# Will this change to a Trainium2 kernel pass its check?

The kernel runs 3 model parts in a row (ast, sdxl, stablelm) on the 8 cores of one Trainium2 chip. It is written with Tile and Bass and kept as a source tree under src/, which a build step joins into one file. The check builds it, runs it in the instruction-level simulator with the race detector on, and compares the outputs with a reference. The source before the change passes.

## The change

~~~diff
--- a/src/ast/layer.py
+++ b/src/ast/layer.py
@@ -16,7 +16,7 @@
         x = p.x_in if i == 0 else p.x
         qkv(k, p, i, x, pieces, warm)
         p.ones = zero_row(k, p.Q)
-        attend(k, p, HEADS, window=(22, 31)[i], filler=constants if i == 1 else None)
+        attend(k, p, HEADS, window=(22, 31)[i], before=constants if i == 1 else None)
         if i == 1:
             sdxl.load_wide(k, ("b_o",))
         pieces = out(k, p, i)
--- a/src/common/arena.py
+++ b/src/common/arena.py
@@ -44,7 +44,7 @@
     mixn1=(30592, 384),
     scratch=(30976, 2304),
     KTc=(33280, 2560),
-    Vs=(18688, 2560),
+    Vs=(43520, 2560),
     Vc=(35840, 3840),
     sdxl_hT=(57600, 3840),
     mem=(62208, 4096),
--- a/src/common/attend.py
+++ b/src/common/attend.py
@@ -1,7 +1,7 @@
 from src.common.dims import ACTF, ALU, AXIS, BF16, HEAD, P, SCALE, UNIT
 from src.common.heads import mix_plan
 V_COLS = HEAD + 2
-def attend(k, p, heads, window, filler=None, gelu_next=True):
+def attend(k, p, heads, window, before=None, after=None):
     ex, nc = k.exchange, k.nc
     att = Attention(k, heads, p)
     k.stream.window(window, p.got["v"])
@@ -11,14 +11,16 @@
         ex.send("mix", mix_plan(heads, u, p.mixT, p.mix_in))
     ready_qk = [p.got["k"], p.got["q"], (k.pool, p.ones), (k.act, k.act.at)]
     ex.sent("mix").wait(nc.scalar, ex.sent("mix").at)
-    if filler:
-        filler()
-    k.warm(3 if filler else 10, k.arena.banks[7])
+    if before:
+        before()
+    k.warm(3 if before else 10, k.arena.banks[7])
     att.run(ready_qk, [p.got["v"]], after_unit)
     p.got["mix"] = ex.got("mix", 8 * heads.slots)
-    if gelu_next:
+    if after:
+        after()
+    else:
         nc.scalar.preload_act_table(ACTF.Gelu_apprx_tanh)
-    k.warm(8, k.arena.banks[5])
+        k.warm(8, k.arena.banks[5])
 class Attention:
     def __init__(self, k, heads, p):
         self.k, self.h = k, heads
--- a/src/sdxl/cross_attention.py
+++ b/src/sdxl/cross_attention.py
@@ -10,10 +10,8 @@
     nc, cols = k.nc, p.cols
     sources = [(p.x[:, a:z], tally, mark) for a, z, tally, mark in pieces]
     g, b = (lambda c: cols.get("g_c", c)), (lambda c: cols.get("b_c", c))
-    filler = lambda: memory.keys_values(k, p)
-    ready = layer_norm(k, p.x, sources, EPS, CHUNKS, g, b, k.arena.banks[6:8], on_act=3, filler=filler)
-    memory.send(k, p)
-    for tally, mark in ready:
+    filler = lambda: k.warm(10, k.arena.banks[5])
+    for tally, mark in layer_norm(k, p.x, sources, EPS, CHUNKS, g, b, k.arena.banks[6:8], on_act=3, filler=filler):
         tally.wait(nc.tensor, mark)
     for half, bank in enumerate(k.arena.banks[0:2]):
         w = k.stream.use(f"sdxl_cq{half}")
@@ -109,7 +107,6 @@
     k.pool.wait(nc.tensor, k.pool.at)
     queries(k, p, pieces)
     tally, mark = p.got["memory"]
-    k.stream.window(39, (tally, mark))
     tally.wait(nc.tensor, mark)
     spread = memory.spread_values(k, p)
     k.exchange.sent("mix").wait(nc.vector, k.exchange.sent("mix").at)
--- a/src/sdxl/layer.py
+++ b/src/sdxl/layer.py
@@ -11,7 +11,7 @@
     qkv(k, p, y0, pieces)
     p.ones = zero_row(k, p.Q)
     gather()
-    attend(k, p, HEADS, window=66, gelu_next=False)
+    attend(k, p, HEADS, window=58, before=lambda: memory.keys(k, p), after=lambda: memory.values(k, p))
     p.load_wide(k, ("b_co", "b_down"))
     memory.clear_q2(k, p)
     return out(k, p, y0)
--- a/src/sdxl/memory.py
+++ b/src/sdxl/memory.py
@@ -29,11 +29,8 @@
         k.act.tick(nc.scalar.copy(dst, out.rearrange("p (c m) -> p c m", c=8)))
         bank.give(k.act)
     p.memT_mark = k.act.at
-def keys_values(k, p):
+def keys(k, p):
     turn(k, p)
-    keys(k, p)
-    values(k, p)
-def keys(k, p):
     nc, bank = k.nc, k.arena.banks[4]
     w = k.stream.use("sdxl_ck")
     k.act.wait(nc.tensor, p.memT_mark)
@@ -60,9 +57,7 @@
     k.pe.wait(nc.scalar, m)
     k.act.tick(nc.scalar.copy(p.v_own[:], bank.ap[:, :OWN_KV]))
     bank.give(k.act)
-    p.v_own_mark = k.act.at
-def send(k, p):
-    k.act.wait(k.nc.gpsimd, p.v_own_mark)
+    k.act.wait(nc.gpsimd, k.act.at)
     k.exchange.send("memory", lambda me, to: key_moves(p, me) + value_moves(p, me))
     p.got["memory"] = k.exchange.got("memory", 8)
 def cuts(start, count, *steps):
--- a/src/sdxl/self_attention.py
+++ b/src/sdxl/self_attention.py
@@ -17,7 +17,7 @@
     )
     pieces = pieces + [(0, WIDTH - WRAP, *pieces[-1][2:])]
     share(k, p, norm, y0, pieces, lambda: k.warm(10, k.arena.banks[5]), buffer=p.h_pair, blocks=WRAP // 128)
-    k.stream.window(13, p.got["pair_a"])
+    k.stream.window(23, p.got["pair_a"])
     k.warm(9, k.arena.banks[5])
     for tally, mark in [*p.h_ready, p.got["pair_a"]]:
         tally.wait(k.nc.tensor, mark)
@@ -30,7 +30,7 @@
     k.dve.tick(nc.vector.tensor_tensor(p.xb[:, :WRAP], y0[:, :], bias[:, :WRAP], op=ALU.add))
     m = k.dve.tick(nc.vector.tensor_tensor(p.xb[:, WRAP:], y0[:, : WIDTH - WRAP], bias[:, WRAP:], op=ALU.add))
     tally, mark = p.got["mix"]
-    k.stream.window(26, (tally, mark))
+    k.stream.window(65, (tally, mark), p.got["memory"])
     tally.wait(nc.tensor, mark)
     ex.sent("y0").wait(nc.vector, ex.sent("y0").at)
     return project(k, p, "sdxl_o", p.mix_in, CHUNKS, PIECES, k.arena.banks[0:4], m)
~~~

## Review

The diff moves Vs from byte 18688 to 43520 in src/common/arena.py, so the first thing to settle is which tensors lie in the 2560 bytes from 43520. Which placements in the arena overlap that range, and how does the file assign addresses and lifetimes?

~~~text
$ cat -n src/common/arena.py | sed -n '1,80p'
1	from src.common.dims import BANK, BF16, F32, P
2	from src.common.tally import Slot
3	RING = 91 * 1024
4	KEPT = RING
5	KEPT_PLAN = dict(
6	    ident=(0, 256),
7	    cols=(256, 1024),
8	    wide=(1280, 9216),
9	    x=(10496, 5120),
10	    xb=(15616, 5120),
11	    xn=(20736, 2560),
12	    hT=(23296, 1920),
13	    mix_in=(25216, 1920),
14	    stats=(27136, 192),
15	    small=(27328, 64),
16	    nm2=(27392, 64),
17	    nmb=(27456, 64),
18	    recs=(27520, 64),
19	    onehot=(27584, 1024),
20	    nmc=(28608, 64),
21	    nmcT=(28672, 1152),
22	    kvc=(29824, 832),
23	    lm_tables=(30656, 512),
24	    lm_cos=(31168, 672),
25	    lm_sin=(31840, 672),
26	    lm_masks=(32512, 512),
27	    idle=(33024, 1024),
28	    lm_shift=(34048, 32),
29	    lm_bias=(34080, 32),
30	)
31	KEPT_BYTES = 34112
32	SHARED = KEPT + KEPT_BYTES
33	SHARED_PLAN = dict(
34	    qT=(0, 1920),
35	    kT=(1920, 1920),
36	    v=(3840, 2560),
37	    Q=(6400, 3840),
38	    K=(10240, 4608),
39	    V=(14848, 3840),
40	    PT0=(18688, 4608),
41	    PT1=(23296, 4608),
42	    mixT=(27904, 2304),
43	    mixn0=(30208, 384),
44	    mixn1=(30592, 384),
45	    scratch=(30976, 2304),
46	    KTc=(33280, 2560),
47	    Vs=(18688, 2560),
48	    Vc=(35840, 3840),
49	    sdxl_hT=(57600, 3840),
50	    mem=(62208, 4096),
51	    memT=(49920, 4096),
52	    q2=(21760, 3840),
53	    PTc=(39680, 3840),
54	    mix_tok=(27904, 2560),
55	    hT_all=(49920, 7680),
56	    sdxl_part=(21760, 7680),
57	    ast_hT=(39680, 2304),
58	    ast_hid=(41984, 4608),
59	    ast_part=(46592, 1536),
60	    ast_sums=(48128, 1536),
61	    sums_in=(39680, 10240),
62	    hid=(57600, 7680),
63	    act0=(65280, 768),
64	    act1=(66048, 768),
65	    lm_hT=(0, 7680),
66	    lm_xres=(12288, 1536),
67	    lm_mix_all=(13824, 10240),
68	    lm_q=(24064, 1344),
69	    lm_k=(25408, 1344),
70	    lm_t0=(26752, 1344),
71	    lm_t1=(28096, 1344),
72	    lm_spun0=(29440, 1344),
73	    lm_spun1=(30784, 1344),
74	    lm_Q=(32128, 2688),
75	    lm_K=(34816, 2688),
76	    lm_PT0=(37504, 1920),
77	    lm_PT1=(39424, 1920),
78	    lm_V=(41344, 1600),
79	    lm_mix=(42944, 1536),
80	    lm_mixT=(44480, 1280),
~~~

Vs now covers 43520 to 46080, begins where PTc ends (39680 plus 3840 is 43520), but, among the printed lines, lies inside ast_hid (41984 plus 4608) and sums_in (39680 plus 10240), and overlaps lm_mix (42944 plus 1536) and lm_mixT (44480 plus 1280). From the diff's hunks in src/sdxl/memory.py, which buffers, banks and waits do turn, keys and values use?

~~~text
$ cat -n src/sdxl/memory.py | sed -n '1,80p'
1	from src.common.dims import BF16, HEAD, P
2	from src.sdxl.config import CHUNKS, MEM, MEM_CHUNKS, OWN_KV
3	def constants(k, p):
4	    nc = k.nc
5	    def pool(emit):
6	        k.pool.wait(nc.gpsimd, k.pool.at)
7	        k.pool.tick(emit())
8	    pool(lambda: nc.gpsimd.memset(p.Vc[:, :, HEAD], 1.0))
9	    pool(lambda: nc.gpsimd.memset(p.nmcT[:], 0.0))
10	    pool(lambda: nc.gpsimd.tensor_copy(p.onehot[:], k.ident[:, 0:4].unsqueeze(2).to_broadcast([P, 4, P])))
11	def clear_q2(k, p):
12	    nc = k.nc
13	    k.pe.wait(nc.gpsimd, k.pe.at)
14	    for side, rows in ((0, slice(HEAD, P)), (1, slice(0, HEAD))):
15	        k.pool.wait(nc.gpsimd, k.pool.at)
16	        k.pool.tick(nc.gpsimd.memset(p.q2[rows, :, side, :], 0.0))
17	def turn(k, p):
18	    nc, banks = k.nc, k.arena.banks
19	    k.loaded("mem", nc.tensor)
20	    for h in range(2):
21	        bank = banks[4 + h]
22	        bank.claim(nc.tensor)
23	        out = bank.ap.bitcast(BF16)
24	        for j in range(8):
25	            c = 8 * h + j
26	            ins = nc.tensor.transpose(out[:, j * P : (j + 1) * P], p.mem[:, c * P : (c + 1) * P], k.ident[:])
27	        k.pe.wait(nc.scalar, k.pe.tick(ins))
28	        dst = p.memT[:, 8 * h : 8 * h + 8, :]
29	        k.act.tick(nc.scalar.copy(dst, out.rearrange("p (c m) -> p c m", c=8)))
30	        bank.give(k.act)
31	    p.memT_mark = k.act.at
32	def keys_values(k, p):
33	    turn(k, p)
34	    keys(k, p)
35	    values(k, p)
36	def keys(k, p):
37	    nc, bank = k.nc, k.arena.banks[4]
38	    w = k.stream.use("sdxl_ck")
39	    k.act.wait(nc.tensor, p.memT_mark)
40	    bank.claim(nc.tensor)
41	    for rows, col in ((P, 0), (OWN_KV - P, P)):
42	        for c in range(MEM_CHUNKS):
43	            ins = nc.tensor.matmul(
44	                bank.ap[:rows, col : col + MEM], lhsT=w[:, c, col : col + rows], rhs=p.memT[:, c, :], start=c == 0, stop=c == MEM_CHUNKS - 1
45	            )
46	    m = k.pe.tick(ins)
47	    k.stream.release("sdxl_ck", m)
48	    k.pe.wait(nc.scalar, m)
49	    k.act.tick(nc.scalar.copy(p.k_own[:, 0, :], bank.ap[:, :MEM]))
50	    k.act.tick(nc.scalar.copy(p.k_own[: OWN_KV - P, 1, :], bank.ap[: OWN_KV - P, MEM : 2 * MEM]))
51	    bank.give(k.act)
52	def values(k, p):
53	    nc, bank = k.nc, k.arena.banks[5]
54	    w = k.stream.use("sdxl_cv")
55	    bank.claim(nc.tensor)
56	    for c in range(MEM_CHUNKS):
57	        ins = nc.tensor.matmul(bank.ap[:, :OWN_KV], lhsT=p.memT[:, c, :], rhs=w[:, c, :], start=c == 0, stop=c == MEM_CHUNKS - 1)
58	    m = k.pe.tick(ins)
59	    k.stream.release("sdxl_cv", m)
60	    k.pe.wait(nc.scalar, m)
61	    k.act.tick(nc.scalar.copy(p.v_own[:], bank.ap[:, :OWN_KV]))
62	    bank.give(k.act)
63	    p.v_own_mark = k.act.at
64	def send(k, p):
65	    k.act.wait(k.nc.gpsimd, p.v_own_mark)
66	    k.exchange.send("memory", lambda me, to: key_moves(p, me) + value_moves(p, me))
67	    p.got["memory"] = k.exchange.got("memory", 8)
68	def cuts(start, count, *steps):
69	    edges = {0, count}
70	    for origin, step in steps:
71	        edges |= {e for e in range(1, count) if (start + e - origin) % step == 0}
72	    edges = sorted(edges)
73	    return [(a, b - a) for a, b in zip(edges, edges[1:])]
74	def key_moves(p, me):
75	    out, first = [], OWN_KV * me
76	    for s, n in cuts(first, OWN_KV, (0, P), (first, P)):
77	        g = first + s
78	        out.append((p.k_own[s % P : s % P + n, s // P, :], p.KTc[g % P : g % P + n, g // P, :]))
79	    return out
80	def value_moves(p, me):
~~~

The arena lines also placed memT at 49920, PT1 at 23296 and q2 at 21760. From the diff's hunks in src/common/attend.py, where do the before and after hooks sit relative to the Attention steps, and which banks and engines do those steps occupy?

~~~text
$ cat -n src/common/attend.py | sed -n '1,80p'
1	from src.common.dims import ACTF, ALU, AXIS, BF16, HEAD, P, SCALE, UNIT
2	from src.common.heads import mix_plan
3	V_COLS = HEAD + 2
4	def attend(k, p, heads, window, filler=None, gelu_next=True):
5	    ex, nc = k.exchange, k.nc
6	    att = Attention(k, heads, p)
7	    k.stream.window(window, p.got["v"])
8	    def after_unit(u):
9	        ex.drain("k", "q", "v")
10	        k.act.wait(nc.gpsimd, k.act.at)
11	        ex.send("mix", mix_plan(heads, u, p.mixT, p.mix_in))
12	    ready_qk = [p.got["k"], p.got["q"], (k.pool, p.ones), (k.act, k.act.at)]
13	    ex.sent("mix").wait(nc.scalar, ex.sent("mix").at)
14	    if filler:
15	        filler()
16	    k.warm(3 if filler else 10, k.arena.banks[7])
17	    att.run(ready_qk, [p.got["v"]], after_unit)
18	    p.got["mix"] = ex.got("mix", 8 * heads.slots)
19	    if gelu_next:
20	        nc.scalar.preload_act_table(ACTF.Gelu_apprx_tanh)
21	    k.warm(8, k.arena.banks[5])
22	class Attention:
23	    def __init__(self, k, heads, p):
24	        self.k, self.h = k, heads
25	        self.Q, self.K, self.V, self.mixT, self.PT, self.mixn = p.Q, p.K, p.V, p.mixT, p.PT, p.mixn
26	        b = k.arena.banks
27	        self.s_banks, self.t_banks, self.a_bank, self.r_bank = b[0:2], [b[2:4], b[4:6]], b[6], b[7]
28	        self.nm2, self.nmb, self.recs = p.maxima
29	        self.row_marks, self.t_marks, self.norm_marks = {}, {}, {}
30	    def run(self, ready_qk, ready_v, after_unit):
31	        nc = self.k.nc
32	        self.ready_v, self.after_unit = ready_v, after_unit
33	        for tally, mark in ready_qk:
34	            tally.wait(nc.tensor, mark)
35	        last = len(self.h.units) - 1
36	        steps = [(u, tb, half) for u in range(last + 1) for tb in range(3) for half in range(2)]
37	        def scores(n, warm=0):
38	            for s in steps[:n]:
39	                self.score(*s)
40	                self.k.warm(warm, self.a_bank, P)
41	            del steps[:n]
42	        scores(6, warm=1)
43	        self.row(0)
44	        scores(2)
45	        lag = None
46	        for u in range(last + 1):
47	            for j in range(3):
48	                self.probs(u, j)
49	                scores(1 if (u, j) > (0, 0) else 2)
50	                if lag is not None:
51	                    self.values(*lag)
52	                lag = (u, j)
53	                if j == 1 and u < last:
54	                    self.row(u + 1)
55	                if j == 2 and u > 0:
56	                    self.turn(u - 1)
57	                scores(1)
58	        self.values(*lag)
59	        self.turn(last)
60	    def score(self, u, tb, half):
61	        k, nc = self.k, self.k.nc
62	        slot, q0, _ = self.h.units[u]
63	        bank = self.s_banks[half]
64	        bank.claim(nc.tensor)
65	        q = self.Q[:, q0 + tb * P : q0 + (tb + 1) * P]
66	        m = k.pe.tick(nc.tensor.matmul(bank.ap[:, :UNIT], lhsT=q, rhs=self.K[:, slot, half * UNIT : (half + 1) * UNIT], start=True, stop=True))
67	        k.pe.wait(nc.vector, m)
68	        k.dve.tick(nc.vector.tensor_reduce(self.nm2[:, u % 2, tb, half : half + 1], bank.ap[:, :UNIT], axis=AXIS.X, op=ALU.max, negate=True))
69	        bank.give(k.dve)
70	        if (tb, half) == (2, 1):
71	            k.dve.wait(nc.vector, k.dve.at)
72	            if u >= 2:
73	                k.pe.wait(nc.vector, self.row_marks[u - 2][0])
74	            nm = self.nm2[:, u % 2]
75	            k.dve.tick(nc.vector.tensor_tensor(self.nmb[:, u % 2, 0:3], nm[:, :, 0], nm[:, :, 1], op=ALU.min))
76	            self.row_marks[u] = [None, k.dve.at]
77	    def row(self, u):
78	        k, nc = self.k, self.k.nc
79	        _, q0, _ = self.h.units[u]
80	        k.dve.wait(nc.tensor, self.row_marks[u][1])
~~~

The hooks sit as follows: before runs ahead of att.run at line 14 while turn uses banks 4 and 5 and keys bank 4; after follows att.run (line 17) and the p.got["mix"] line behind it, and k_own goes to KTc. Open hazards: Vs sharing with ast_hid or sums_in, memT over hT_all, send order on gpsimd, stream windows. From attend.py line 80 on, which banks and engines end att.run?

~~~text
$ cat -n src/common/attend.py | sed -n '77,150p'
77	    def row(self, u):
78	        k, nc = self.k, self.k.nc
79	        _, q0, _ = self.h.units[u]
80	        k.dve.wait(nc.tensor, self.row_marks[u][1])
81	        self.r_bank.claim(nc.tensor)
82	        out = self.r_bank.ap[HEAD : HEAD + 1]
83	        for tb in range(3):
84	            ins = nc.tensor.matmul(out[:, tb * P : (tb + 1) * P], lhsT=self.nmb[:, u % 2, tb : tb + 1], rhs=k.ident[:], start=True, stop=True)
85	        m = self.row_marks[u][0] = k.pe.tick(ins)
86	        k.pe.wait(nc.scalar, m)
87	        self.row_marks[u][1] = k.act.tick(nc.scalar.copy(self.Q[HEAD : HEAD + 1, q0 : q0 + UNIT], out[:, :UNIT]))
88	        self.r_bank.give(k.act)
89	    def probs(self, u, j):
90	        k, nc = self.k, self.k.nc
91	        slot, q0, _ = self.h.units[u]
92	        if j == 0:
93	            k.act.wait(nc.tensor, self.row_marks[u][1])
94	        pair = self.t_banks[(3 * u + j) % 2]
95	        for i, bank in enumerate(pair):
96	            bank.claim(nc.tensor)
97	            keys = self.K[:, slot, (2 * j + i) * P : (2 * j + i + 1) * P]
98	            ins = nc.tensor.matmul(bank.ap[:, :UNIT], lhsT=keys, rhs=self.Q[:, q0 : q0 + UNIT], start=True, stop=True)
99	        k.pe.wait(nc.scalar, k.pe.tick(ins))
100	        first = 2 + 2 * ((3 * u + j) % 2)
101	        src = k.arena.psum[:, first : first + 2, :UNIT]
102	        pt = self.PT[u % 2]
103	        if j == 0:
104	            pt.claim(nc.scalar)
105	        self.t_marks[u, j] = k.act.tick(nc.scalar.activation(pt.ap[:, 2 * j : 2 * j + 2, :], src, ACTF.Exp, scale=SCALE))
106	        for bank in pair:
107	            bank.give(k.act)
108	    def values(self, u, j):
109	        k, nc = self.k, self.k.nc
110	        slot, _, _ = self.h.units[u]
111	        if (u, j) == (0, 0):
112	            for tally, mark in self.ready_v:
113	                tally.wait(nc.tensor, mark)
114	        if j == 0:
115	            self.a_bank.claim(nc.tensor)
116	        k.act.wait(nc.tensor, self.t_marks[u, j])
117	        pt, n = self.PT[u % 2], HEAD + 1
118	        for c in (2 * j, 2 * j + 1):
119	            v = self.V[:, c, V_COLS * slot : V_COLS * slot + n]
120	            for tb in range(3):
121	                ins = nc.tensor.matmul(
122	                    self.a_bank.ap[:, tb * n : (tb + 1) * n],
123	                    lhsT=pt.ap[:, c, tb * P : (tb + 1) * P],
124	                    rhs=v,
125	                    start=(c, tb) == (0, 0),
126	                    stop=c == 5,
127	                    skip_group_check=True,
128	                )
129	        if j < 2:
130	            return
131	        k.pe.wait(nc.vector, k.pe.tick(ins))
132	        pt.give(k.pe)
133	        sums = self.a_bank.ap[:, : 3 * n].rearrange("t (b n) -> t b n", b=3)
134	        rec = self.recs[:, u % 2, 0:3]
135	        k.dve.wait(nc.vector, k.dve.tick(nc.vector.reciprocal(rec, sums[:, :, HEAD])))
136	        mixn = self.mixn[u % 2]
137	        mixn.claim(nc.vector)
138	        k.dve.tick(nc.vector.tensor_tensor(mixn.ap, sums[:, :, :HEAD], rec.unsqueeze(2).to_broadcast([P, 3, HEAD]), op=ALU.mult))
139	        self.a_bank.give(k.dve)
140	        self.norm_marks[u] = k.dve.at
141	    def turn(self, u):
142	        k, nc = self.k, self.k.nc
143	        slot, q0, _ = self.h.units[u]
144	        rows = self.h.mix_rows(slot)
145	        k.dve.wait(nc.tensor, self.norm_marks[u])
146	        self.r_bank.claim(nc.tensor)
147	        out, mixn = self.r_bank.ap.bitcast(BF16)[rows], self.mixn[u % 2]
148	        for tb in range(3):
149	            ins = nc.tensor.transpose(out[:, tb * P : (tb + 1) * P], mixn.ap[:, tb, :], k.ident[:])
150	        k.pe.wait(nc.scalar, k.pe.tick(ins))
~~~

In src/sdxl/memory.py, line 66 sends key_moves and value_moves, and the listing stopped at line 80, where value_moves begins. Which tile do the peers write, which tile does spread_values read, and what waits separate them?

~~~text
$ cat -n src/sdxl/memory.py | sed -n '80,130p'
80	def value_moves(p, me):
81	    return [(p.v_own[:], p.Vs[:, OWN_KV * me : OWN_KV * (me + 1)])]
82	def spread_values(k, p):
83	    tally, mark = p.got["memory"]
84	    tally.wait(k.nc.vector, mark)
85	    return k.dve.tick(k.nc.vector.tensor_copy(p.Vc[:, :, :HEAD], p.Vs[:].rearrange("m (h e) -> m h e", e=HEAD)))
~~~

Lines 81 to 85 of src/sdxl/memory.py show that peers write Vs and that spread_values reads it after the memory semaphore. The Vs bytes at the receiver decide the remote write. Where in src/ are Vs, KTc, k_own, v_own, memT, h_pair, hT_all, sums_in and ast_hid bound or used?

~~~text
$ grep -rnE '\bVs\b|KTc|k_own|v_own|memT|h_pair|hT_all|sums_in|ast_hid|\.mem\b|"mem"|\bVc\b|PTc|y0_|kvc' src
src/sdxl/self_attention.py:19:    share(k, p, norm, y0, pieces, lambda: k.warm(10, k.arena.banks[5]), buffer=p.h_pair, blocks=WRAP // 128)
src/sdxl/mlp.py:61:    moves = [(p.part[q : q + n, chunk, :], p.sums_in[row : row + n, slot, :]) for row, n, chunk, q in runs]
src/sdxl/mlp.py:78:            rhs = p.sums_in[:, slot, part] if slot else p.part[:OWN, 0, part]
src/sdxl/plan.py:32:        self.h_pair, self.h_pair_read = a.shared("sdxl_hT", [P, 2, CHUNKS, OWN], BF16), None
src/sdxl/plan.py:38:        self.mem = a.shared("mem", [MEM, MEM_CHUNKS * P], BF16)
src/sdxl/plan.py:39:        self.memT = a.shared("memT", [P, MEM_CHUNKS, MEM], BF16)
src/sdxl/plan.py:40:        self.k_own = a.kept("kvc", [P, 2, MEM], BF16, tag="k_own")
src/sdxl/plan.py:41:        self.v_own = a.put("v_own", [MEM, OWN_KV], BF16, KEPT + KEPT_PLAN["kvc"][0] + 512)
src/sdxl/plan.py:42:        self.KTc = a.shared("KTc", [P, CHUNKS, MEM], BF16)
src/sdxl/plan.py:43:        self.Vs = a.shared("Vs", [MEM, WIDTH], BF16)
src/sdxl/plan.py:44:        self.Vc = a.shared("Vc", [MEM, 2 * CHUNKS, HEAD + 2], BF16)
src/sdxl/plan.py:49:        self.PTc = a.shared("PTc", [P, 2 * CHUNKS, OWN], BF16)
src/sdxl/plan.py:52:        self.hT_all = a.shared("hT_all", [P, 4, CHUNKS, OWN], BF16)
src/sdxl/plan.py:56:        self.sums_in = a.shared("sums_in", [OWN, 4, WIDTH], BF16)
src/sdxl/plan.py:64:            Side("mem", lambda: k.side("mem", self.mem[:], k.ins["sdxl_mem"][:, :]), 4096),
src/sdxl/memory.py:8:    pool(lambda: nc.gpsimd.memset(p.Vc[:, :, HEAD], 1.0))
src/sdxl/memory.py:19:    k.loaded("mem", nc.tensor)
src/sdxl/memory.py:26:            ins = nc.tensor.transpose(out[:, j * P : (j + 1) * P], p.mem[:, c * P : (c + 1) * P], k.ident[:])
src/sdxl/memory.py:28:        dst = p.memT[:, 8 * h : 8 * h + 8, :]
src/sdxl/memory.py:31:    p.memT_mark = k.act.at
src/sdxl/memory.py:39:    k.act.wait(nc.tensor, p.memT_mark)
src/sdxl/memory.py:44:                bank.ap[:rows, col : col + MEM], lhsT=w[:, c, col : col + rows], rhs=p.memT[:, c, :], start=c == 0, stop=c == MEM_CHUNKS - 1
src/sdxl/memory.py:49:    k.act.tick(nc.scalar.copy(p.k_own[:, 0, :], bank.ap[:, :MEM]))
src/sdxl/memory.py:50:    k.act.tick(nc.scalar.copy(p.k_own[: OWN_KV - P, 1, :], bank.ap[: OWN_KV - P, MEM : 2 * MEM]))
src/sdxl/memory.py:57:        ins = nc.tensor.matmul(bank.ap[:, :OWN_KV], lhsT=p.memT[:, c, :], rhs=w[:, c, :], start=c == 0, stop=c == MEM_CHUNKS - 1)
src/sdxl/memory.py:61:    k.act.tick(nc.scalar.copy(p.v_own[:], bank.ap[:, :OWN_KV]))
src/sdxl/memory.py:63:    p.v_own_mark = k.act.at
src/sdxl/memory.py:65:    k.act.wait(k.nc.gpsimd, p.v_own_mark)
src/sdxl/memory.py:78:        out.append((p.k_own[s % P : s % P + n, s // P, :], p.KTc[g % P : g % P + n, g // P, :]))
src/sdxl/memory.py:81:    return [(p.v_own[:], p.Vs[:, OWN_KV * me : OWN_KV * (me + 1)])]
src/sdxl/memory.py:85:    return k.dve.tick(k.nc.vector.tensor_copy(p.Vc[:, :, :HEAD], p.Vs[:].rearrange("m (h e) -> m h e", e=HEAD)))
src/sdxl/cross_attention.py:38:        ins = nc.tensor.matmul(bank.ap[:OWN, j * MEM : (j + 1) * MEM], lhsT=p.q2[:, pair, side, :], rhs=p.KTc[:, pair, :], start=True, stop=True)
src/sdxl/cross_attention.py:68:            nc.tensor.matmul(out, lhsT=p.KTc[:, pair, :], rhs=p.q2[:, pair].rearrange("p s n -> p (s n)"), start=True, stop=False)
src/sdxl/cross_attention.py:71:        dst = p.PTc[:, 2 * first + 4 * half : 2 * first + 4 * half + 4, :].rearrange("p h n -> p (h n)")
src/sdxl/cross_attention.py:85:            ins = nc.tensor.matmul(bank.ap[:OWN, j * V_COLS : (j + 1) * V_COLS], lhsT=p.PTc[:, h, :], rhs=p.Vc[:, h, :V_COLS], start=True, stop=True)
src/schedule.py:20:    y0_all = nc.dram_tensor("y0_all", [TOKENS, 768], BF16)
src/schedule.py:47:    with section(k, "sdxl_attention", apart=(y0_all,), late=lambda: hand_over(k, y0_all, "y0", ranks=(0,))):
src/schedule.py:48:        pieces = sdxl.attention(k, s, a.y0, pieces, a.x_mark, lambda: ast.gather(k, a, y0_all))
src/schedule.py:49:    store(tc, outs[0], y0_all)
src/common/arena.py:22:    kvc=(29824, 832),
(67 lines in all)
~~~

The diff also renumbers stream windows (66 to 58, 26 to 65, 13 to 23, 39 dropped) and adds an extra argument. Where is the stream defined, which order do sdxl_ck, sdxl_cv, sdxl_o and sdxl_cq take in it, and what windows exist?

~~~text
$ grep -rnE 'class Stream|def window|\.window\(|window=|sdxl_c[kvqo]|sdxl_o|def use|def release|class Exchange|def send|def got|def drain|def sent|def preload|def warm' src
src/sdxl/self_attention.py:20:    k.stream.window(13, p.got["pair_a"])
src/sdxl/self_attention.py:33:    k.stream.window(26, (tally, mark))
src/sdxl/self_attention.py:36:    return project(k, p, "sdxl_o", p.mix_in, CHUNKS, PIECES, k.arena.banks[0:4], m)
src/sdxl/layer.py:14:    attend(k, p, HEADS, window=66, gelu_next=False)
src/sdxl/mlp.py:32:    k.stream.window(17, (k.pe, k.pe.at))
src/sdxl/mlp.py:59:def send_slot(k, p, slot):
src/sdxl/mlp.py:68:    k.stream.window(9, *got.values())
src/sdxl/memory.py:38:    w = k.stream.use("sdxl_ck")
src/sdxl/memory.py:47:    k.stream.release("sdxl_ck", m)
src/sdxl/memory.py:54:    w = k.stream.use("sdxl_cv")
src/sdxl/memory.py:59:    k.stream.release("sdxl_cv", m)
src/sdxl/memory.py:64:def send(k, p):
src/sdxl/cross_attention.py:19:        w = k.stream.use(f"sdxl_cq{half}")
src/sdxl/cross_attention.py:24:        k.stream.release(f"sdxl_cq{half}", m)
src/sdxl/cross_attention.py:112:    k.stream.window(39, (tally, mark))
src/sdxl/cross_attention.py:117:    def warm(n):
src/sdxl/cross_attention.py:144:    return project(k, p, "sdxl_co", p.mix_in, CHUNKS, PIECES, k.arena.banks[0:4], xb_mark)
src/schedule.py:27:        k.stream.window(2)
src/schedule.py:29:        k.stream.window(10)
src/schedule.py:35:        def warm():
src/schedule.py:41:            k.stream.window(8, h_arrived)
src/schedule.py:66:    at = [e.name for e in weights].index("sdxl_o0")
src/common/core.py:23:    def warm(self, n, bank, cols=512):
src/common/stream.py:22:class Stream:
src/common/stream.py:34:    def use(self, name, eng=None):
src/common/stream.py:42:    def release(self, name, mark=None):
src/common/stream.py:44:    def window(self, kilobytes, *after):
src/common/mlp.py:46:            k.stream.window(c.windows[got], (tally, mark))
src/common/exchange.py:6:class Exchange:
src/common/exchange.py:14:    def sent(self, name):
src/common/exchange.py:18:    def send(self, name, plan, distances=range(CORES), ends=None):
src/common/exchange.py:68:    def got(self, name, senders):
src/common/exchange.py:70:    def drain(self, *names):
src/common/attend.py:7:    k.stream.window(window, p.got["v"])
src/ast/layer.py:19:        attend(k, p, HEADS, window=(22, 31)[i], filler=constants if i == 1 else None)
src/ast/attention.py:34:    k.stream.window(13, (tally, mark))
src/stablelm/inputs.py:19:    k.stream.window(40, *p.got["lm_h"])
src/stablelm/attention.py:81:    def warm(h, n):
~~~

The first grep bound Vs, KTc, k_own and v_own in src/sdxl/plan.py lines 32 to 56, and v_own at kvc plus 512; the second showed where sdxl_ck, sdxl_cv and sdxl_o are used before the change, and the windows; their order in the stream was not shown. In which order does plan.py list the weights and tiles, and how does it load mem?

~~~text
$ cat -n src/sdxl/plan.py | sed -n '12,88p'
12	def memory_weights(k):
13	    return [Entry(f"sdxl_{key}", rows(k.ins[f"sdxl_w_{key}"], 0, MEM_CHUNKS), MEM_CHUNKS, OWN_KV) for key in ("ck", "cv")]
14	def weights(k):
15	    out = [HalfEntry(f"sdxl_{key}", k.ins[f"sdxl_w_{key}"], CHUNKS, HEADS) for key in ("k", "q", "v")]
16	    for key in ("o", "cq", "co"):
17	        out += halves(k, key)
18	    for i in range(2):
19	        for key in ("gate", "up"):
20	            out.append(Entry(f"sdxl_{key}{i}", rows(k.ins[f"sdxl_w_{key}"], 0, CHUNKS, 640 * i, 640), CHUNKS, 640))
21	    out += [Entry(f"sdxl_down{i}", rows(k.ins["sdxl_w_down"], 5 * i, 5), 5, WIDTH) for i in range(2)]
22	    return out
23	class Plan:
24	    def __init__(self, k, ast):
25	        a = k.arena
26	        self.got = ast.got
27	        self.cols = self.columns(k)
28	        self.x = a.kept("x", [OWN, WIDTH], F32, tag="sdxl_x")
29	        self.xb = a.kept("xb", [OWN, WIDTH], F32, tag="sdxl_xb")
30	        self.y1 = a.kept("x", [OWN, WIDTH], BF16, tag="sdxl_y1")
31	        self.wide = a.kept("wide", [OWN, len(WIDE_KEYS), WIDTH], BF16, tag="sdxl_wide")
32	        self.h_pair, self.h_pair_read = a.shared("sdxl_hT", [P, 2, CHUNKS, OWN], BF16), None
33	        self.qT, self.kT = (a.shared(n, [P, CHUNKS // 2, 2 * OWN], BF16, tag=f"sdxl_{n}") for n in ("qT", "kT"))
34	        self.v = a.shared("v", [OWN, 2, WIDTH // 2], BF16, tag="sdxl_v")
35	        self.Q, self.K, self.V, self.PT, self.mixn, self.mix_in = ast.Q, ast.K, ast.V, ast.PT, ast.mixn, ast.mix_in
36	        self.maxima = ast.maxima
37	        self.mixT = a.shared("mixT", [P, 3 * UNIT], BF16, tag="sdxl_mixT")
38	        self.mem = a.shared("mem", [MEM, MEM_CHUNKS * P], BF16)
39	        self.memT = a.shared("memT", [P, MEM_CHUNKS, MEM], BF16)
40	        self.k_own = a.kept("kvc", [P, 2, MEM], BF16, tag="k_own")
41	        self.v_own = a.put("v_own", [MEM, OWN_KV], BF16, KEPT + KEPT_PLAN["kvc"][0] + 512)
42	        self.KTc = a.shared("KTc", [P, CHUNKS, MEM], BF16)
43	        self.Vs = a.shared("Vs", [MEM, WIDTH], BF16)
44	        self.Vc = a.shared("Vc", [MEM, 2 * CHUNKS, HEAD + 2], BF16)
45	        self.onehot = a.kept("onehot", [P, 4, P], BF16)
46	        self.q2 = a.shared("q2", [P, CHUNKS, 2, OWN], BF16)
47	        self.nmc = a.kept("nmc", [OWN, 2 * CHUNKS], BF16)
48	        self.nmcT = a.kept("nmcT", [P, 3, 2 * OWN], BF16)
49	        self.PTc = a.shared("PTc", [P, 2 * CHUNKS, OWN], BF16)
50	        self.mix_tok = a.shared("mix_tok", [OWN, 2 * CHUNKS, HEAD], BF16)
51	        self.rec = a.kept("stats", [OWN, 2 * CHUNKS], F32, tag="sdxl_rec")
52	        self.hT_all = a.shared("hT_all", [P, 4, CHUNKS, OWN], BF16)
53	        self.acts = [Slot(a.shared(f"act{i}", [P, UNIT], BF16)[:]) for i in range(2)]
54	        self.hid = a.shared("hid", [P, OWN_BLOCKS, 4 * OWN], BF16)
55	        self.part = a.shared("sdxl_part", [P, 3, WIDTH], BF16)
56	        self.sums_in = a.shared("sums_in", [OWN, 4, WIDTH], BF16)
57	    def wide_of(self, key):
58	        return self.wide[:, WIDE_KEYS.index(key), :]
59	    def columns(self, k):
60	        parts = [(key, k.ins[f"sdxl_{key}"][:]) for key in COLUMN_KEYS]
61	        return Columns(k, "sdxl", KEPT + KEPT_PLAN["cols"][0] + 480, parts, SHARED + SHARED_PLAN["scratch"][0] + 256)
62	    def memory_items(self, k):
63	        return [
64	            Side("mem", lambda: k.side("mem", self.mem[:], k.ins["sdxl_mem"][:, :]), 4096),
65	            *memory_weights(k),
66	        ]
67	    def load_wide(self, k, keys):
68	        k.dve.wait(k.nc.sync, k.dve.at)
69	        for key in keys:
70	            k.side(f"sdxl_{key}", self.wide_of(key), k.ins[f"sdxl_{key}"][:].partition_broadcast(OWN))
~~~

plan.py line 62 gathers mem, sdxl_ck and sdxl_cv as memory_items, separate from weights, and did not show where they enter the stream; the grep showed src/schedule.py line 66 indexing sdxl_o0. Does schedule.py put ck and cv ahead of sdxl_o0, and which section runs just before, and what joins it to the SDXL section?

~~~text
$ cat -n src/schedule.py | sed -n '14,78p'
14	from src.stablelm import plan as lm_plan
15	from src.stablelm.config import BLOCKS
16	def run(tc, ins, outs):
17	    nc = tc.nc
18	    k = Core(tc, ins, outs)
19	    k.norm = NormBuffers(k)
20	    y0_all = nc.dram_tensor("y0_all", [TOKENS, 768], BF16)
21	    y1_all = nc.dram_tensor("y1_all", [TOKENS, 1280], BF16)
22	    a = ast_plan.Plan(k)
23	    s = sdxl_plan.Plan(k, a)
24	    q = lm_plan.Plan(k, s)
25	    with section(k, "ast"):
26	        k.stream.add(stream_order(k, a, s, q))
27	        k.stream.window(2)
28	        a.cols.load(nc.sync)
29	        k.stream.window(10)
30	        q.load_table(k)
31	        k.start_warm()
32	        identity(k)
33	        k.norm.start(k)
34	        memory.constants(k, s)
35	        def warm():
36	            k.warm(10, k.arena.banks[5])
37	        def constants():
38	            s.cols.turn(k.arena.banks[5])
39	            lm_plan.constants(k, q, *k.arena.banks[4:6])
40	        def more_loads(h_arrived):
41	            k.stream.window(8, h_arrived)
42	            s.cols.load(nc.sync)
43	            q.cols.load(nc.sync)
44	            q.load_angles(k)
45	        a.more_loads = more_loads
46	        pieces = ast.run(k, a, warm, constants, s)
47	    with section(k, "sdxl_attention", apart=(y0_all,), late=lambda: hand_over(k, y0_all, "y0", ranks=(0,))):
48	        pieces = sdxl.attention(k, s, a.y0, pieces, a.x_mark, lambda: ast.gather(k, a, y0_all))
49	    store(tc, outs[0], y0_all)
50	    with section(k, "sdxl"):
51	        pieces = sdxl.rest(k, s, pieces, lambda: lm.clear(k, q))
52	    with section(k, "lm_norm", apart=(y1_all,), late=lambda: hand_over(k, y1_all, "y1", ranks=(0,), eng=nc.sync)):
53	        lm.norm(k, q, pieces)
54	        sdxl.gather(k, s, y1_all)
55	    store(tc, outs[1], y1_all)
56	    with section(k, "lm", apart=q.rows):
57	        lm.rest(k, q)
58	        for t in range(3):
59	            hand_over(k, q.rows[t], f"lm_y{t}", ranks=(0,))
60	        k.exchange.drain()
61	    for (first, n), rows in zip(BLOCKS, q.rows):
62	        store(tc, outs[2][first : first + n, :], rows)
63	    print("loads outside the windows:", k.stream.late)
64	def stream_order(k, a, s, q):
65	    weights = sdxl_plan.weights(k)
66	    at = [e.name for e in weights].index("sdxl_o0")
67	    return a.items(k) + weights[:at] + s.memory_items(k) + weights[at:] + lm_plan.weights(k)
68	def store(tc, out, src):
69	    for arm in tc.SwitchCoreId([mybir.EngineType.SP]):
70	        if rank_of(arm) == 0:
71	            tc.nc.sync.dma_start(out=out[:, :], in_=src[: out.shape[0], :])
~~~

schedule.py line 67 puts memory_items ahead of sdxl_o0, so ck and cv keep their place in the list. The open point is whether a load in a window must wait for a release that comes later. How does src/common/stream.py, named by the earlier grep, issue loads in window, use and release?

~~~text
$ cat -n src/common/stream.py | sed -n '1,80p'
1	from src.common.arena import RING
2	from src.common.chip import ARMS, rank_of
3	from src.common.dims import HEAD, P
4	from src.common.tally import Tally
5	STEP = 3200
6	AHEAD = 4
7	class Entry:
8	    def __init__(self, name, src, chunks, cols):
9	        self.name, self.src, self.chunks, self.cols = name, src, chunks, cols
10	        self.bytes = 2 * chunks * cols
11	        self.offset = self.ap = None
12	        self.marks = []
13	        self.freed = None
14	class HalfEntry(Entry):
15	    def __init__(self, name, w, chunks, heads):
16	        self.w, self.widths = w, [n * HEAD for _, n in heads.runs[0]]
17	        self.firsts = [[first * HEAD for first, _ in half] for half in heads.runs]
18	        super().__init__(name, None, chunks, sum(self.widths))
19	class Side:
20	    def __init__(self, name, emit, size):
21	        self.name, self.emit, self.bytes = name, emit, size
22	class Stream:
23	    def __init__(self, k):
24	        self.k, self.nc, self.eng = k, k.nc, k.nc.sync
25	        self.sems = [Tally(k.tc, f"load{i}") for i in range(2 * AHEAD)]
26	        self.queue, self.resident, self.by_name, self.late = [], [], {}, []
27	        self.head = 0
28	        self.steps = []
29	    def add(self, items):
30	        self.queue += items
31	        for e in items:
32	            assert e.name not in self.by_name, e.name
33	            self.by_name[e.name] = e
34	    def use(self, name, eng=None):
35	        e = self.by_name[name]
36	        while e.ap is None:
37	            self.late.append(self.queue[0].name)
38	            assert self._next(), f"{name}: the ring is too small for this order"
39	        for tally, mark in e.marks:
40	            tally.wait(eng or self.nc.tensor, mark)
41	        return e.ap
42	    def release(self, name, mark=None):
43	        self.by_name[name].freed = self.k.pe.at if mark is None else mark
44	    def window(self, kilobytes, *after):
45	        left = 1024 * kilobytes
46	        while self.queue and self.queue[0].bytes <= left:
47	            size = self.queue[0].bytes
48	            for tally, mark in after:
49	                tally.wait(self.eng, mark)
50	            if not self._next():
51	                return
52	            left -= size
53	    def _next(self):
54	        e = self.queue[0]
55	        if isinstance(e, Side):
56	            self.queue.pop(0)
57	            e.emit()
58	            return True
59	        at = self.head if self.head + e.bytes <= RING else 0
60	        over = [r for r in self.resident if r.offset < at + e.bytes and r.offset + r.bytes > at]
61	        if any(r.freed is None for r in over):
62	            return False
63	        self.queue.pop(0)
64	        for r in over:
65	            self.k.pe.wait(self.eng, r.freed)
66	        self.resident = [r for r in self.resident if r not in over] + [e]
67	        e.offset = at
68	        flat = self.k.arena.ring[:, at // 2 : at // 2 + e.bytes // 2]
69	        e.ap = flat.rearrange("p (c m) -> p c m", c=e.chunks)
70	        step = max(1, STEP // (2 * e.cols))
71	        for c in range(0, e.chunks, step):
72	            part = slice(c, min(c + step, e.chunks))
73	            if isinstance(e, HalfEntry):
74	                self._step(lambda rank: self._half(e, part, rank % 2), by_rank=True, loads=2)
75	            else:
76	                self._step(lambda rank: [(e.ap[:, part], e.src[:, part])])
77	        e.marks = self.steps[-AHEAD:]
78	        self.head = at + e.bytes
79	        return True
80	    def _half(self, e, part, half):
~~~

stream.py showed that _next waits for PE release marks already recorded at emission, and a window stops when an unreleased resident entry overlaps the place needed, so ring releases bring no forward wait; window also makes the load queue wait for the marks passed to it. Still open is the memory exchange. In src/common/exchange.py, does send wait for peers, are semaphores cleared, and what do got, sent and drain count?

~~~text
$ cat -n src/common/exchange.py | sed -n '1,80p'
1	from concourse import bass
2	from src.common.chip import ARMS, ENGINES, FAR, NEAR, place_of, rank_of
3	from src.common.dims import CORES
4	from src.common.tally import Tally
5	PORTS = 32
6	class Exchange:
7	    def __init__(self, k):
8	        self.k, self.nc = k, k.nc
9	        self.arrivals, self.departures = {}, {}
10	    def arrived(self, name):
11	        if name not in self.arrivals:
12	            self.arrivals[name] = Tally(self.k.tc, f"arrived_{name}")
13	        return self.arrivals[name]
14	    def sent(self, name):
15	        if name not in self.departures:
16	            self.departures[name] = Tally(self.k.tc, f"sent_{name}")
17	        return self.departures[name]
18	    def send(self, name, plan, distances=range(CORES), ends=None):
19	        ends = ends or (lambda d: name)
20	        for d in distances:
21	            self.arrived(ends(d))
22	        counts, idle = set(), []
23	        for arm in self.nc.gpsimd.switch_core_id(n=ARMS):
24	            me = rank_of(arm)
25	            transfers = []
26	            for mask, group in ((NEAR, range(0, 4)), (FAR, range(4, 8))):
27	                pieces = []
28	                for d in distances:
29	                    if d not in group:
30	                        continue
31	                    moves = plan(me, me ^ d)
32	                    end = dict(write_sem=self.arrived(ends(d)).sem, **place_of(arm, me ^ d))
33	                    moves = [m for src, dst in moves for m in cut(src, dst)]
34	                    if mask == FAR:
35	                        moves = moves[len(moves) // 2 :] + moves[: len(moves) // 2]
36	                    pieces += [([src], [bass.Dst(dst, **end)]) for src, dst in moves]
37	                if pieces:
38	                    transfers.append(bass.RemoteDMATransfer(dma_engine_mask=mask, pieces=pieces))
39	            if transfers:
40	                self.nc.gpsimd.remote_dma_fused(transfers, local_sem=self.sent(name).sem)
41	                counts.add(ENGINES * len(transfers))
42	            else:
43	                idle.append(rank_of(arm))
44	        assert len(counts) == 1, (name, counts)
45	        if idle:
46	            for arm in self.nc.gpsimd.switch_core_id(n=ARMS):
47	                if rank_of(arm) in idle:
48	                    self.nc.gpsimd.sem_inc(self.sent(name).sem, max(counts))
49	        self.sent(name).expect(counts.pop())
50	    def spread(self, name, src, slot):
51	        self.send(name, lambda me, to: [(src, slot(me))], distances=(2, 4, 6, 1), ends=lambda d: f"{name}{d}")
52	        for arm in self.nc.vector.switch_core_id(n=ARMS):
53	            self.nc.vector.tensor_copy(slot(rank_of(arm)), src).then_inc(self.k.dve.sem, 1)
54	        self.k.dve.expect(1)
55	        marks = [(self.k.dve, self.k.dve.at), self.got(f"{name}1", 1)]
56	        for d in (2, 4, 6):
57	            tally, mark = self.got(f"{name}{d}", 1)
58	            marks.append((tally, mark))
59	            tally.wait(self.nc.gpsimd, mark)
60	            self.send(f"{name}_on", lambda me, to, d=d: [(slot(me ^ d), slot(me ^ d))], distances=(1,))
61	        return marks + [self.got(f"{name}_on", 3)]
62	    def reached(self, eng, marks, halfway):
63	        tally, mark = marks[2]
64	        tally.wait(eng, mark)
65	        halfway()
66	        for tally, mark in marks:
67	            tally.wait(eng, mark)
68	    def got(self, name, senders):
69	        return self.arrived(name), self.arrived(name).expect(ENGINES * senders)
70	    def drain(self, *names):
71	        for name, tally in self.departures.items():
72	            if not names or name in names:
73	                tally.wait(self.nc.gpsimd, tally.at)
74	def cut(src, dst):
75	    side = dst if "SB" in str(dst.space) else src
76	    first, n = side.start_partition(), side.shape[0]
77	    edges = [0] + [e for e in range(1, n) if (first + e) % PORTS == 0] + [n]
78	    return [(src[a:z], dst[a:z]) for a, z in zip(edges, edges[1:])]
~~~

exchange.py showed that send has no wait of its own for peers, that each name has its own arrival tally, and that no clear occurs in these lines. The earlier load of mem (62208 plus 4096, over act0 and act1) after pair_a is still open. In src/sdxl/self_attention.py, a diff hunk, what precedes pair_a and the q, k, v sends?

~~~text
$ cat -n src/sdxl/self_attention.py | sed -n '1,60p'
1	from src.common.dims import ALU
2	from src.common.mlp import Norm, share
3	from src.common.qkv import Split, kqv
4	from src.common.residual import project
5	from src.sdxl.config import CHUNKS, EPS, HEADS, PIECES, WIDTH
6	WRAP = 768
7	def qkv(k, p, y0, pieces):
8	    cols = p.cols
9	    norm = Norm(
10	        CHUNKS,
11	        EPS,
12	        lambda c: cols.get("g_a", c),
13	        lambda c: cols.get("b_a", c),
14	        on_act=3,
15	        groups=(((0, 1), "pair_a"),),
16	        targets=lambda b: [b, b + 6] if b < 4 else [b],
17	    )
18	    pieces = pieces + [(0, WIDTH - WRAP, *pieces[-1][2:])]
19	    share(k, p, norm, y0, pieces, lambda: k.warm(10, k.arena.banks[5]), buffer=p.h_pair, blocks=WRAP // 128)
20	    k.stream.window(13, p.got["pair_a"])
21	    k.warm(9, k.arena.banks[5])
22	    for tally, mark in [*p.h_ready, p.got["pair_a"]]:
23	        tally.wait(k.nc.tensor, mark)
24	    kqv(k, p, Split("sdxl", HEADS, CHUNKS, blocks=(2, 2, 1), pieces=((0, 320), (320, 320))))
25	def out(k, p, y0):
26	    nc, ex = k.nc, k.exchange
27	    bias = p.wide_of("b_o")
28	    k.loaded("sdxl_b_o", nc.vector)
29	    k.dve.wait(nc.vector, p.x_mark)
30	    k.dve.tick(nc.vector.tensor_tensor(p.xb[:, :WRAP], y0[:, :], bias[:, :WRAP], op=ALU.add))
31	    m = k.dve.tick(nc.vector.tensor_tensor(p.xb[:, WRAP:], y0[:, : WIDTH - WRAP], bias[:, WRAP:], op=ALU.add))
32	    tally, mark = p.got["mix"]
33	    k.stream.window(26, (tally, mark))
34	    tally.wait(nc.tensor, mark)
35	    ex.sent("y0").wait(nc.vector, ex.sent("y0").at)
36	    return project(k, p, "sdxl_o", p.mix_in, CHUNKS, PIECES, k.arena.banks[0:4], m)
~~~

self_attention.py answered in part: share takes norm, y0 and pieces, pair_a is waited for on the load queue before the window, and PE waits for it before kqv; the sends themselves were not shown. Closed on read lines: Vs against attention tiles, memory counts, ring order. Still open in part: AST reads of ast_hid. Does the check find any race there?

## Verdict

1. Change: keys runs before att.run, values and the memory send after it; Vs moves to 43520; two load windows grow (13 to 23, 26 to 65), one shrinks (66 to 58) and one (39) is dropped.
2. Peer writes: exchange.send has no wait for the receiver (exchange.py 18-49), so a fast core can write Vs and KTc while a slow one is in att.run. Formerly the send came in cross-attention. At 18688, Vs would have hit PT0. Now Vs is 43520-46080 and KTc 33280-35840; Q, K, V, PT0, PT1, mixT and mixn end by 30976, and PTc ends at 43520.
3. Vs overlaps ast_hid and sums_in. The sender has awaited v (attend.py 111-113), likely from every core after its AST layers; sums_in likely follows cross-attention. Neither chain was read in full.
4. memT starts at 49920, clear of attention tiles; hT_all comes later. mem covers act0 and the first 256 bytes of act1, and its load likely follows pair_a; this stays open but small.
5. Source: values copies v_own on ACT, then gpsimd waits for k.act.at, which covers k_own too. Banks 4 and 5 are claimed and given.
6. Streams: ck and cv precede sdxl_o0 (schedule.py 67); _next waits for recorded releases, else stops. The window of 65 waits for memory after each core has issued its send, so no cycle is seen.
7. Counts: memory has its own tally and one send.
8. The heaviest risk, early writes into Vs, comes out safe by placement: passes.

Forecast: passes.

## The check

~~~text
tile_stack_ast_sdxl_stablelm.py: 38 modules, 2179 lines
Relative error of output 0 in the simulator: 3.789e-03
Relative error of output 1 in the simulator: 4.636e-03
Relative error of output 2 in the simulator: 4.814e-03
1 passed
~~~

## What the pass rests on

The check passed with three relative errors below 0.005, which does not show why. The likely support is the new Vs address, away from PT0. Which lines bind PT0, PT1 and the PT tile, and is Vs=(43520, 2560) a line of its own in src/common/arena.py?

~~~text
$ grep -rnE 'PT[01]|self\.PT\b|PT\{|Vs=\(' src
src/sdxl/plan.py:35:        self.Q, self.K, self.V, self.PT, self.mixn, self.mix_in = ast.Q, ast.K, ast.V, ast.PT, ast.mixn, ast.mix_in
src/common/arena.py:40:    PT0=(18688, 4608),
src/common/arena.py:41:    PT1=(23296, 4608),
src/common/arena.py:47:    Vs=(43520, 2560),
src/common/arena.py:76:    lm_PT0=(37504, 1920),
src/common/arena.py:77:    lm_PT1=(39424, 1920),
src/common/attend.py:27:        self.Q, self.K, self.V, self.mixT, self.PT, self.mixn = p.Q, p.K, p.V, p.mixT, p.PT, p.mixn
src/common/attend.py:104:        pt = self.PT[u % 2]
src/common/attend.py:119:        pt, n = self.PT[u % 2], HEAD + 1
src/ast/plan.py:31:        self.x_in = a.put("x_in", [OWN, WIDTH], BF16, SHARED + SHARED_PLAN["PT1"][0])
src/ast/plan.py:44:        self.PT = [Slot(a.shared(f"PT{i}", [P, 6, UNIT], BF16)[:]) for i in range(2)]
src/stablelm/plan.py:41:        self.PT = [Slot(a.shared(f"lm_PT{i}", [P, 3, POSITIONS], BF16)[:]) for i in range(2)]
~~~

The lines bind PT to PT0 and PT1 at src/ast/plan.py line 44, shared by SDXL at src/sdxl/plan.py line 35, and Vs has line 47 of the arena alone. Does returning Vs to 18688, over PT0, with the early memory send kept, make the check fail, and by which checker?

The address of Vs guards PT0. Peers write Vs through value_moves after their own att.run, and exchange.send has no wait for the receiver. The sender has waited for q, k and v, but for nothing that follows the receiver's att.run. With Vs at 18688 its 2560 bytes lie inside PT0 (18688 plus 4608), which ACT writes in probs and PE reads in values. Nothing then orders the remote write against those accesses, so the race detector should report a data race.

~~~diff
--- a/src/common/arena.py
+++ b/src/common/arena.py
@@ -44,7 +44,7 @@
     mixn1=(30592, 384),
     scratch=(30976, 2304),
     KTc=(33280, 2560),
-    Vs=(43520, 2560),
+    Vs=(18688, 2560),
     Vc=(35840, 3840),
     sdxl_hT=(57600, 3840),
     mem=(62208, 4096),
~~~

The build succeeds and the run ends in a data race, a RaceCondition between a peer's remote DMA write into Vs and an ACT write or PE read of PT0 on the receiving core.

~~~text
tile_stack_ast_sdxl_stablelm.py: 38 modules, 2179 lines
E   concourse.bass_interp.WorkerRaceCondition: Worker process crashed during simulation: 1 (exit code 1), 2 (exit code 1), 3 (exit code 1), 4 (exit code 1)
E   Worker 1 raised bass_rust.RaceCondition: Multi-core race on timed_kernel/Vs_143: prior op issued by core 0, current op issued by core 2 (detected on core 0)
E   WRITE(timed_kernel/Vs_143) without proper synchronization with prior op READ(timed_kernel/PT0_119) which is core 0 PE instruction #1123, but this WRITE is only synchronized with core 0 PE instructions through #909.
E   Prior Instruction I-22057 :  PE Matmult out=[dt.float32@psum_set+3202:[[4096, 128], [1, 65]]] in=[dt.bfloat16@timed_kernel/V_111_set+132:[[1188, 128], [1, 65]], dt.bfloat16@timed_kernel/PT0_119_set+256:[[2304, 128], [1, 128]]] start_tensor_calc=False stop_tensor_calc=False tile_size=(128, 128) tile_position=(0, 0)  layer=timed_kernel
E   Current Instruction I-22648 :  PL RemoteDMAHostgenTriggerAnt out=[dt.bfloat16@timed_kernel/KTc_142_set+82176:[[1280, 32], [1, 128]], dt.bfloat16@timed_kernel/KTc_142_set+123136:[[1280, 32], [1, 128]], dt.bfloat16@timed_kernel/KTc_142_set+384:[[1280, 32], [1, 128]], dt.bfloat16@timed_kernel/KTc_142_set+41344:[[1280, 32], [1, 128]], dt.bfloat16@timed_kernel/KTc_142_set+82304:[[1280, 32], [1, 128]], dt.bfloat16@timed_kernel/Vs_143_set+320:[[1280, 32], [1, 160]], dt.bfloat16@timed_kernel/Vs_143_set+41280:[[1280, 32], [1, 160]], dt.bfloat16@timed_kernel/Vs_143_set+82240:[[1280, 32], [1, 160]], dt.bfloat16@timed_kernel/Vs_143_set+123200:[[1280, 32], [1, 160]], dt.bfloat16@timed_kernel/KTc_142_set+82176:[[1280, 32], [1, 128]], dt.bfloat16@timed_kernel/KTc_142_set+123136:[[1280, 32], [1, 128]], dt.bfloat16@timed_kernel/KTc_142_set+384:[[1280, 32], [1, 128]], dt.bfloat16@timed_kernel/KTc_142_set+41344:[[1280, 32], [1, 128]], dt.bfloat16@timed_kernel/KTc_142_set+82304:[[1280, 32], [1, 128]], dt.bfloat16@timed_kernel/Vs_143_set+320:[[1280, 32], [1, 160]], dt.bfloat16@timed_kernel/Vs_143_set
E   Prior READ AP: PhysicalAccessPattern(ap=[[2304, 128], [1, 128]], offset=256, dtype=dt.bfloat16, dynamic_ap_info=None, memref='timed_kernel/PT0_119', memsetref='timed_kernel/PT0_119_set', shape_register=None, bass_ap=None)
E   Current WRITE AP: PhysicalAccessPattern(ap=[[1280, 32], [1, 160]], offset=123200, dtype=dt.bfloat16, dynamic_ap_info=None, memref='timed_kernel/Vs_143', memsetref='timed_kernel/Vs_143_set', shape_register=None, bass_ap=None)
E   Shadow view of prior READ:451
E   Shadow view of current WRITE:1592
E   Prior Instruction Traceback:
E     File "test_sim_stack_ast_sdxl_stablelm.py", line 1161, in test_tile_stack_ast_sdxl_stablelm
E       _rtest()
E     File "test_sim_stack_ast_sdxl_stablelm.py", line 867, in test_tile_stack_ast_sdxl_stablelm
E       _ret = tile_stack_ast_sdxl_stablelm_kernel(tc, ins, outs)
E     File "src/main.py:26, in tile_stack_ast_sdxl_stablelm_kernel
E       schedule__run(tc, ins, outs)
E     File "src/schedule.py:48, in schedule__run
E       pieces = sdxl_layer__attention(k, s, a.y0, pieces, a.x_mark, lambda: ast_layer__gather(k, a, y0_all))
E     File "src/sdxl/layer.py:14, in sdxl_layer__attention
E       common_attend__attend(k, p, sdxl_config__HEADS, window=58, before=lambda: sdxl_memory__keys(k, p), after=lambda: sdxl_memory__values(k, p))
E     File "src/common/attend.py:17, in common_attend__attend
E       att.run(ready_qk, [p.got["v"]], after_unit)
E     File "src/common/attend.py:53, in run
E       self.values(*lag)
E     File "src/common/attend.py:123, in values
E       ins = nc.tensor.matmul(
E   Current Instruction Traceback:
E     File "test_sim_stack_ast_sdxl_stablelm.py", line 1161, in test_tile_stack_ast_sdxl_stablelm
E       _rtest()
E     File "test_sim_stack_ast_sdxl_stablelm.py", line 867, in test_tile_stack_ast_sdxl_stablelm
E       _ret = tile_stack_ast_sdxl_stablelm_kernel(tc, ins, outs)
E     File "src/main.py:26, in tile_stack_ast_sdxl_stablelm_kernel
E       schedule__run(tc, ins, outs)
E     File
E   (The other workers' errors are in this exception's `raised`, and on stderr.)
1 failed
~~~

## Why

The changed kernel passes with Vs at 43520 in src/common/arena.py, outside PT0 (18688 to 23296). values in src/sdxl/memory.py now sends memory after the sender's own att.run, and exchange.send contains no wait for the receiver. Putting Vs back at 18688, with all else kept, made the detector raise RaceCondition on core 0: core 2's remote write to Vs was synchronized with core 0's PE only through instruction #909, while PE #1123 read PT0 in att.run's values. That run isolates the address; it does not isolate the new load windows or the load of mem.

In these runs, with the memory send after att.run, Vs inside PT0 failed and Vs at 43520 held, while the source before the change passed with Vs at 18688 and the send in cross-attention.

Read before the verdict: src/common/arena.py:1-80, src/sdxl/memory.py:1-80, src/common/attend.py:1-80, src/common/attend.py:77-150, src/sdxl/memory.py:80-130, src/sdxl/plan.py:12-88, src/schedule.py:14-78, src/common/stream.py:1-80, src/common/exchange.py:1-80, src/sdxl/self_attention.py:1-60.
